# Will this change to a Trainium2 kernel pass its check?

The kernel runs 3 model parts in a row (granite350, mixerl, yuan) on the 8 cores of one Trainium2 chip. It is written with Tile and Bass and kept as a source tree under src/, which a build step joins into one file. The check builds it, runs it in the instruction-level simulator with the race detector on, and compares the outputs with a reference. The source before the change passes.

## The change

~~~diff
--- a/src/order.py
+++ b/src/order.py
@@ -30,7 +30,7 @@
     ("add", 5), ("gate", 6), ("gscale", 6), ("gscale", 7), ("hid", 6), ("gate", 7), ("yscale",), ("hid", 7), ("ygate", 0), ("yrow",), ("ygate", 1),
     ("yact", 0), ("yact", 1), ("yhid", 0), ("ygate", 2), ("yact", 2), ("yhid", 1), ("ygate", 3), ("yact", 3), ("yhid", 2), ("ygate", 4), ("yact", 4),
     ("yhid", 3), ("ygate", 5), ("yact", 5), ("yhid", 4), ("hturn", 6), ("yhid", 5), ("down", 6), ("hturn", 7), ("dsend", 6), ("down", 7),
-    ("dsend", 7), ("ydn", 0, 0), ("ydn", 0, 1), ("ydn", 1, 0), ("ydn", 1, 1), ("add", 6), ("add", 7), ("home", 2), ("yadd", 0, 0), ("show", 0),
-    ("show", 1), ("yadd", 0, 1), ("yadd", 1, 0), ("yadd", 1, 1), ("show", 2), ("show", 3), ("show", 4),
+    ("dsend", 7), ("ydn", 0, 0), ("ydn", 0, 1), ("ydn", 1, 0), ("ydn", 1, 1), ("add", 6), ("add", 7), ("home", 2), ("yadd", 0, 0), ("yhome", 0, 0), ("show", 0),
+    ("show", 1), ("yadd", 0, 1), ("yhome", 0, 1), ("yadd", 1, 0), ("yhome", 1, 0), ("yadd", 1, 1), ("yhome", 1, 1), ("show", 2), ("show", 3), ("show", 4),
 ]
 
--- a/src/outputs.py
+++ b/src/outputs.py
@@ -1,5 +1,6 @@
+from concourse import mybir
 from src.common import home
-from src.common.exchange import PIECE
+from src.common.isa import CORES
 from src.granite350.plan import OUT
 def kept(k):
     return k.t.g_yall0, k.t.g_yall1, k.t.g_yall2
@@ -12,22 +13,29 @@
         sends += [(left["y1", i], slots(m.m_yall[:, i]), m.m_y[:, i], k.y1_in) for i in range(3)]
     home.send(k, sends)
     return at
+def send_last(k, i, h, at, left):
+    home.send(k, [(left["y2", i, h], (k.t.y_yall0, k.t.y_yall1)[i][:, h], k.t.y_y[:, i, h], k.y2_in[i])])
+    return at
+SENDS = 15
 def show(k, g, at, left):
     inc = k.nc.gpsimd.sem_inc
     if g > 2:
-        k.nc.gpsimd.wait_ge(k.y2_in[g - 3], 2 * PIECE)
+        home.landed(k, [(k.y2_in[g - 3], 2)], SENDS if g == 4 else 0)
         inc(k.shown[f"y_yall{g - 3}"], 1)
         return at
     a, b = OUT[g]
-    home.landed(k, [(k.y0_in[g], b - a), *([(k.y1_in, 3)] if g == 1 else [])], 11 if g == 2 else 0)
+    home.landed(k, [(k.y0_in[g], b - a), *([(k.y1_in, 3)] if g == 1 else [])], 0)
     inc(k.shown[f"g_yall{g}"], 1)
     if g == 1:
         inc(k.shown["m_yall"], 1)
     return at
 def store(k, outs):
     tiles = lambda out: out.rearrange("(t p) d -> p t d", p=128)
-    for out, (a, b), x in ((outs[0], OUT[0], kept(k)[0]), (outs[0], OUT[1], kept(k)[1]), (outs[1], (0, 3), k.t.m_yall), (outs[0], OUT[2], kept(k)[2])):
-        k.nc.sync.dma_start(out=tiles(out)[:, a:b], in_=x[:])
-    for i, (queue, x) in enumerate(((k.nc.scalar, k.t.y_yall0), (k.nc.sync, k.t.y_yall1))):
-        queue.dma_start(out=outs[2][i * 128 : i * 128 + 128], in_=x[:].rearrange("p h r d -> p (h r d)"))
+    for arm in k.tc.SwitchCoreId([mybir.EngineType.SP], n=home.ARMS):
+        if arm.logical % CORES:
+            continue
+        for out, (a, b), x in ((outs[0], OUT[0], kept(k)[0]), (outs[0], OUT[1], kept(k)[1]), (outs[1], (0, 3), k.t.m_yall), (outs[0], OUT[2], kept(k)[2])):
+            k.nc.sync.dma_start(out=tiles(out)[:, a:b], in_=x[:])
+        for i, x in enumerate((k.t.y_yall0, k.t.y_yall1)):
+            k.nc.sync.dma_start(out=outs[2][i * 128 : i * 128 + 128], in_=x[:].rearrange("p h r d -> p (h r d)"))
 
--- a/src/schedule.py
+++ b/src/schedule.py
@@ -4,7 +4,7 @@
 from src.mixerl import channels, finish as mixer_finish, norm, plan as mixer_plan, prepare as mixer_prepare, tokens
 from src.yuan import down, fold, gate, plan as yuan_plan
 STEPS = {
-    "consts": consts.emit, "clear": consts.clear, "home": outputs.send, "show": outputs.show,
+    "consts": consts.emit, "clear": consts.clear, "home": outputs.send, "yhome": outputs.send_last, "show": outputs.show,
     "prepare": prepare.fold, "others": prepare.others, "squares": scales.squares, "scales": scales.scales,
     "turn": front.turn, "project": front.project, "rotate": front.rotate, "split": front.split,
     "peak": attend.peak, "row": attend.row, "score": attend.score, "value": attend.value, "norm": attend.norm, "mix": attend.mix,
--- a/src/yuan/down.py
+++ b/src/yuan/down.py
@@ -1,4 +1,4 @@
-from src.common import banks, exchange, parts, stream
+from src.common import banks, parts, stream
 from src.common.isa import A, P
 from src.yuan.config import BLOCKS
 def down(k, i, h, at, left):
@@ -25,8 +25,7 @@
     (pe, act, dve, pool), bank = parts.collect(k, "y", q, at, left)
     nc.vector.wait_ge(k.pe, pe)
     nc.vector.tensor_tensor(out=m.y_y[:, i, h], in0=k.banks[bank][:, 0:P], in1=m.m_y[:, i], op=A.add).then_inc(k.dve, 1)
-    banks.give(left, bank, (k.dve, dve + 1))
-    nc.gpsimd.wait_ge(k.dve, dve + 1)
-    exchange.gather(k, (m.y_yall0, m.y_yall1)[i][:, h], m.y_y[:, i, h], k.y2_in[i])
+    left["y2", i, h] = (k.dve, dve + 1)
+    banks.give(left, bank, left["y2", i, h])
     return pe, act, dve + 1, pool
 
~~~

## Review

The change moves the last exchange of the y2 tiles from exchange.gather to home.send, with stores under one core only. Which lines of src name home.send, landed, ARMS, gather, PIECE and the y2 semaphores?

~~~text
$ grep -rnE 'home\.|ARMS|gather|PIECE|y2_in|y_yall|y1_in|y0_in' src
src/main.py:17:            nc.gpsimd.wait_ge(k.sent, k.sends * exchange.PIECE)
src/outputs.py:2:from src.common.exchange import PIECE
src/outputs.py:10:    sends = [(left["y0", t], slots(kept(k)[g][:, t - a]), m.g_y[:, t], k.y0_in[g]) for t in range(a, b)]
src/outputs.py:12:        sends += [(left["y1", i], slots(m.m_yall[:, i]), m.m_y[:, i], k.y1_in) for i in range(3)]
src/outputs.py:13:    home.send(k, sends)
src/outputs.py:18:        k.nc.gpsimd.wait_ge(k.y2_in[g - 3], 2 * PIECE)
src/outputs.py:19:        inc(k.shown[f"y_yall{g - 3}"], 1)
src/outputs.py:22:    home.landed(k, [(k.y0_in[g], b - a), *([(k.y1_in, 3)] if g == 1 else [])], 11 if g == 2 else 0)
src/outputs.py:31:    for i, (queue, x) in enumerate(((k.nc.scalar, k.t.y_yall0), (k.nc.sync, k.t.y_yall1))):
src/common/parts.py:36:    nc.tensor.wait_ge(landed, exchange.PIECE * (again + 1))
src/common/kit.py:14:    k.y0_in, k.y2_in = ([nc.alloc_semaphore(f"{n}{i}") for i in range(c)] for n, c in (("y0_in", 3), ("y2_in", 2)))
src/common/kit.py:15:    k.y1_in, k.h2_in, k.yt_in = (nc.alloc_semaphore(n) for n in ("y1_in", "h2_in", "yt_in"))
src/common/kit.py:17:    k.shown = {n: tc.alloc_semaphore(f"shown {n}", fresh=True) for n in ("g_yall0", "g_yall1", "g_yall2", "m_yall", "y_yall0", "y_yall1")}
src/common/arena.py:38:YUAN_OUT = {"y_yall0": ((2, 8, 128), BF), "y_yall1": ((2, 8, 128), BF), "y_y": ((2, 2, 128), BF)}
src/common/home.py:3:ARMS = 128
src/common/home.py:8:    for arm in g.switch_core_id(n=ARMS):
src/common/home.py:11:        assert home.peer_dma_mask.bit_count() == ENGINES[rank]
src/common/home.py:14:            g.remote_dma(slots[:, rank], block, landed, k.posted, home.peer_pid, home.peer_routing_id, home.peer_dma_mask)
src/common/home.py:17:    for arm in g.switch_core_id(n=ARMS):
src/common/stream.py:1:from src.common.exchange import PIECE
src/common/stream.py:21:    return None, (landed, PIECE), None, None
src/common/exchange.py:1:PIECE, CREDIT = 16, 16
src/common/exchange.py:2:def gather(k, out, mine, landed, pattern="R p f -> S p R f", **sizes):
src/common/exchange.py:4:    assert sent.ins.remote_sem_inc() == PIECE
src/common/exchange.py:8:    assert sent.ins.remote_sem_inc() == PIECE
src/granite350/output.py:9:    exchange.gather(k, m.g_mixg[:, s], m.g_mix[:, t], k.mix_in[s])
src/granite350/output.py:17:    nc.tensor.wait_ge(k.mix_in[s], exchange.PIECE * (t // SLOTS + 1))
src/granite350/output.py:44:    exchange.gather(k, m.g_x1g[:, s], m.g_x1[:, t], k.x1_in[s])
src/granite350/plan.py:2:from src.common.home import ARMS
src/granite350/plan.py:31:    for arm in k.nc.sync.switch_core_id(n=ARMS):
src/granite350/ffn.py:6:    landed = (k.x1_in[s], exchange.PIECE * (t // SLOTS + 1))
src/granite350/ffn.py:16:    nc.tensor.wait_ge(k.x1_in[s], exchange.PIECE * (t // SLOTS + 1))
src/mixerl/tokens.py:62:    exchange.gather(k, m.m_h2g[:], m.m_h2t[:], k.h2_in)
src/mixerl/norm.py:10:    exchange.gather(k, m.m_bg[:, i], m.m_bs[:, i], k.stat_in[i])
src/mixerl/norm.py:16:    nc.vector.wait_ge(k.stat_in[i], exchange.PIECE)
src/mixerl/channels.py:26:    nc.tensor.wait_ge(k.h2_in, exchange.PIECE)
src/mixerl/channels.py:33:    nc.vector.wait_ge(k.h2_in, exchange.PIECE)
src/mixerl/finish.py:27:        exchange.gather(k, m.y_g[:], m.y_t[:], k.yt_in)
src/yuan/down.py:30:    exchange.gather(k, (m.y_yall0, m.y_yall1)[i][:, h], m.y_y[:, i, h], k.y2_in[i])
src/yuan/gate.py:7:    pe, act, dve, pool = rms.scale(k, at, sums, m.y_hr[:], 4 * EPS, (k.yt_in, exchange.PIECE))
(41 lines in all)
~~~

The grep listed the users: src/common/home.py holds send, landed and ARMS, with k.posted as one of the semaphores given to remote_dma at line 14. How do send and landed loop over the arms, and which counts do they wait for?

~~~text
$ cat -n src/common/home.py | sed -n '1,50p'
1	from concourse.replica_groups import get_cc_xor_peer_info
2	from src.common.isa import CORES
3	ARMS = 128
4	ENGINES = (16, 16, 16, 16, 8, 8, 8, 8)
5	TOTAL = sum(ENGINES)
6	def send(k, sends):
7	    g = k.nc.gpsimd
8	    for arm in g.switch_core_id(n=ARMS):
9	        rank = arm.logical % CORES
10	        home = get_cc_xor_peer_info(arm.logical, rank)
11	        assert home.peer_dma_mask.bit_count() == ENGINES[rank]
12	        for ready, slots, block, landed in sends:
13	            g.wait_ge(*ready)
14	            g.remote_dma(slots[:, rank], block, landed, k.posted, home.peer_pid, home.peer_routing_id, home.peer_dma_mask)
15	def landed(k, waits, posts):
16	    g = k.nc.gpsimd
17	    for arm in g.switch_core_id(n=ARMS):
18	        rank = arm.logical % CORES
19	        for sem, count in waits if rank == 0 else ():
20	            g.wait_ge(sem, count * TOTAL)
21	        if posts:
22	            g.wait_ge(k.posted, posts * ENGINES[rank])
~~~

The grep showed that src/main.py line 17 waits on k.sent for k.sends pieces. What stands around that wait, and how are the steps, the stores and the end of the kernel ordered?

~~~text
$ cat -n src/main.py | sed -n '1,60p'
1	from src import outputs, schedule
2	from src.common import arena, exchange, kit
3	from src.granite350 import plan as granite_plan
4	from src.mixerl import plan as mixer_plan
5	from src.yuan import plan as yuan_plan
6	def input_shard_spec():
7	    return {**granite_plan.SPEC, **mixer_plan.SPEC, **yuan_plan.SPEC}
8	def tile_stack_granite350_mixerl_yuan_kernel(tc, ins, outs):
9	    nc = tc.nc
10	    with arena.slab_of(nc):
11	        k = kit.open_kit(tc, ins)
12	        tensors = {name: x[:] for name, x in vars(k.t).items()}
13	        done = {(sem, 1): [tensors.pop(name)] for name, sem in k.shown.items()}
14	        done[k.end, 5] = [*tensors.values(), *(b[:] for b in k.banks)]
15	        with tc.tile_critical(name="layers", done=done):
16	            schedule.run(k)
17	            nc.gpsimd.wait_ge(k.sent, k.sends * exchange.PIECE)
18	            nc.gpsimd.wait_ge(k.told, k.credits * exchange.CREDIT)
19	            for engine in (nc.tensor, nc.scalar, nc.vector, nc.gpsimd, nc.sync):
20	                engine.drain().then_inc(k.end, 1)
21	        outputs.store(k, outs)
~~~

Where do the arena offsets put y_yall0, y_yall1 and y_y, and which other tiles may lie on those bytes?

~~~text
$ cat -n src/common/arena.py | sed -n '1,80p'
1	from types import SimpleNamespace
2	from src.common.isa import BANK, BF, F32, P
3	CONSTS = {
4	    "ident": ((128,), BF), "mask": ((128,), BF), "mask_t": ((2, 128), BF), "ones": ((128,), F32), "neg": ((128,), F32),
5	    "half": ((8,), F32), "onesb": ((128,), BF), "negb": ((128,), BF), "rows": ((128,), BF), "cols": ((45,), F32), "colb": ((16,), BF),
6	}
7	GRANITE_W = {"g_wo": ((8, 128), BF), "g_wgu": ((8, 512), BF), "g_wd": ((2, 1024), BF)}
8	MIXER_W = {"m_wtu": ((3, 512), BF), "m_wtd": ((4, 384), BF), "m_wup": ((8, 512), BF), "m_wdn": ((4, 1024), BF), "m_row": ((3, 128), BF), "m_vec": ((3, 128), BF)}
9	YUAN_W = {"y_w": ((8, 1376), BF), "y_wd": ((6, 2048), BF), "y_stage": ((3, 1376), BF), "y_fold": ((2, 344), F32), "y_dg": ((2, 128), BF)}
10	KEPT = {
11	    "m_bs": ((3, 6), F32), "m_bg": ((3, 8, 6), F32), "g_yall0": ((3, 1024), BF), "g_yall1": ((2, 1024), BF), "g_yall2": ((3, 1024), BF), "m_yall": ((3, 1024), BF),
12	    "g_y": ((8, 128), BF), "m_y": ((3, 128), BF), "g_part": ((3, 1024), BF), "g_parts": ((3, 8, 128), BF),
13	}
14	GRANITE_FRONT = {
15	    "g_x": ((8, 1024), BF), "g_wqkv": ((8, 256), BF), "g_gain": ((8,), BF), "g_ga": ((8,), F32), "g_cs": ((8, 2, 32), BF), "g_rstd": ((8,), F32), "g_xt": ((3, 8, 128), BF), "g_ss": ((8,), F32), "g_csr": ((3, 2, 32), F32), "g_t1": ((3, 2, 32), F32), "g_t2": ((3, 2, 32), F32),
16	    "g_qk": ((3, 192), BF), "g_q": ((8, 2, 128), BF), "g_k": ((1024,), BF), "g_v": ((8, 66), BF), "g_nmx": ((2, 2), F32),
17	    "g_nm": ((2,), BF), "g_p": ((8, 2, 128), BF), "g_rs": ((2,), F32), "g_mixn": ((128,), BF),
18	}
19	GRANITE_FFN = {
20	    "g_xs": ((8, 128), BF), "g_mix": ((8, 128), BF), "g_mixg": ((3, 8, 128), BF), "g_x1n": ((8, 128), F32), "g_x1b": ((2, 128), BF),
21	    "g_junk1": ((8, 128), BF), "g_x1": ((8, 65), F32), "g_x1g": ((3, 8, 65), F32), "g_hr": ((8,), F32), "g_cc": ((8,), F32),
22	    "g_th": ((256,), F32), "g_tmp": ((256,), F32), "g_hid": ((2, 256), BF), "g_hidt": ((2, 128), BF),
23	}
24	JUNK = {"y_w": YUAN_W["y_w"], "g_junk": ((1024,), BF)}
25	MIXER = {
26	    "m_h2g": ((8, 210), F32), "m_h": ((3, 128), F32), "m_hb": ((3, 128), BF), "m_u": ((4, 128), BF), "m_mv": ((3, 2), F32), "m_rs": ((3,), F32), "m_sh": ((3,), F32),
27	    "m_x2": ((3, 128), F32), "m_xb": ((3, 128), BF), "m_h2t": ((210,), F32), "m_hid": ((4, 384), BF), "m_srow": ((512,), BF), "m_bcol": ((4,), F32),
28	    "m_rh": ((2, 3), BF), "m_nm": ((3,), BF), "m_nrow": ((384,), BF), "m_rows": ((384,), F32), "m_junk": ((2, 128), BF), "y_t": ((130,), F32), "y_g": ((8, 130), F32),
29	    "m_parts": ((3, 8, 128), BF),
30	}
31	MIXER_PART = {"m_part": ((3, 1024), BF)}
32	MIXER_PRE = {"m_h2g": MIXER["m_h2g"], "m_pre": ((2, 384), F32)}
33	YUAN = {
34	    "y_hr": ((2,), F32), "y_r": ((2,), F32), "y_rh": ((2, 2), BF), "y_rows": ((256,), F32), "y_gh": ((3, 256), F32), "y_th": ((3, 256), F32),
35	    "y_hid": ((6, 256), BF),
36	}
37	YUAN_PARTS = {"y_part": ((4, 1024), BF), "y_parts": ((4, 8, 128), BF)}
38	YUAN_OUT = {"y_yall0": ((2, 8, 128), BF), "y_yall1": ((2, 8, 128), BF), "y_y": ((2, 2, 128), BF)}
39	LAYOUT = [
40	    ("consts", CONSTS, None), ("granite_w", GRANITE_W, None), ("mixer_w", MIXER_W, None), ("yuan_w", YUAN_W, None), ("kept", KEPT, None),
41	    ("junk", JUNK, "yuan_w"), ("front", GRANITE_FRONT, None), ("ffn", GRANITE_FFN, None), ("mixer", MIXER, "front"), ("mixer_part", MIXER_PART, "front"), ("mixer_pre", MIXER_PRE, "front"), ("yuan", {**MIXER, **YUAN}, "front"), ("yuan_out", YUAN_OUT, "front"),
42	    ("yuan_parts", YUAN_PARTS, "mixer_w"),
43	]
44	SIZE = {BF: 2, F32: 4}
45	def bytes_of(shape, dtype):
46	    n = SIZE[dtype]
47	    for d in shape:
48	        n *= d
49	    return (n + 31) // 32 * 32
50	def offsets():
51	    base, end, out = {}, 0, {}
52	    for region, tensors, on in LAYOUT:
53	        at = base[region] = end if on is None else base[on]
54	        for name, (shape, dtype) in tensors.items():
55	            out[name] = at
56	            at += bytes_of(shape, dtype)
57	        end = max(end, at)
58	    return out, end
59	def slab_of(nc):
60	    return nc.sbuf_tensor("slab", [P, offsets()[1] // 4], F32)
61	def open_slab(nc):
62	    table, size = offsets()
63	    start = nc.sbuf_base - size
64	    assert start % 32 == 0
65	    return SimpleNamespace(
66	        **{name: nc.alloc_sbuf_tensor_at(name, [P, *shape], dtype, offset=start + table[name])
67	           for name, (shape, dtype) in {name: x for _, tensors, _ in LAYOUT for name, x in tensors.items()}.items()})
68	def open_banks(nc):
69	    return [nc.alloc_psum_tensor(f"bank{i}", [P, BANK], F32) for i in range(8)]
~~~

The lines show yuan_out based on front, so y_yall0 lies on m_h2g and m_part, y_yall1 on the further bytes of these two and on m_h, and y_y on the end of m_h and on mixer tiles after it. The lines of main.py showed stores after the critical block, and waits for k.sent and k.told before the drains. In which order does src/order.py list the steps around home, ydn, yadd and show?

~~~text
$ cat -n src/order.py | sed -n '1,45p'
1	ORDER = [
2	    ("consts",), ("turn", 0, 0), ("squares", 0), ("scales", 0), ("clear", 0), ("clear", 1), ("clear", 2), ("prepare",), ("turn", 1, 1), ("clear", 3),
3	    ("project", 0), ("squares", 1), ("turn", 2, 0), ("scales", 1), ("squares", 2), ("project", 1), ("rotate", 0), ("scales", 2), ("project", 2),
4	    ("rotate", 1), ("split", 0), ("rotate", 2), ("split", 1), ("peak", 0, 0), ("others",), ("split", 2), ("diag", 0), ("row", 0), ("peak", 1, 0),
5	    ("turn", 3, 1), ("row", 1), ("peak", 2, 0), ("peak", 2, 1), ("score", 0, 0), ("row", 2), ("value", 0, 0), ("score", 1, 0), ("norm", 0),
6	    ("mix", 0), ("value", 1, 0), ("squares", 3), ("send", 0), ("score", 2, 0), ("norm", 1), ("score", 2, 1), ("mix", 1), ("scales", 3), ("mvec",),
7	    ("value", 2, 0), ("value", 2, 1), ("send", 1), ("norm", 2), ("mix", 2), ("send", 2), ("project", 3), ("rotate", 3), ("turn", 4, 0),
8	    ("squares", 4), ("split", 3), ("scales", 4), ("turn", 5, 1), ("resid", 0), ("project", 4), ("squares", 5), ("rturn", 0), ("resid", 1),
9	    ("rotate", 4), ("scales", 5), ("resid", 2), ("rturn", 1), ("turn", 6, 0), ("project", 5), ("rturn", 2), ("peak", 3, 0), ("rotate", 5),
10	    ("split", 4), ("squares", 6), ("peak", 3, 1), ("split", 5), ("scales", 6), ("turn", 7, 1), ("project", 6), ("squares", 7), ("rotate", 6),
11	    ("split", 6), ("scales", 7), ("row", 3), ("gscale", 0), ("peak", 4, 0), ("gate", 0), ("hid", 0), ("project", 7), ("gscale", 1), ("hturn", 0),
12	    ("gate", 1), ("gscale", 2), ("rotate", 7), ("down", 0), ("hid", 1), ("hturn", 1), ("gate", 2), ("dsend", 0), ("down", 1), ("hid", 2),
13	    ("hturn", 2), ("down", 2), ("dsend", 1), ("split", 7), ("score", 3, 0), ("dsend", 2), ("peak", 4, 1), ("peak", 4, 2), ("peak", 4, 3),
14	    ("score", 3, 1), ("value", 3, 0), ("row", 4), ("peak", 5, 0), ("peak", 5, 1), ("value", 3, 1), ("score", 4, 0), ("score", 4, 1), ("score", 4, 2),
15	    ("norm", 3), ("peak", 5, 2), ("value", 4, 0), ("mix", 3), ("peak", 5, 3), ("value", 4, 1), ("value", 4, 2), ("send", 3), ("norm", 4), ("row", 5),
16	    ("peak", 6, 0), ("mix", 4), ("add", 0), ("score", 5, 0), ("score", 5, 1), ("send", 4), ("mstat", 0), ("score", 5, 2), ("peak", 6, 1),
17	    ("value", 5, 0), ("mprep", 0), ("value", 5, 1), ("add", 1), ("value", 5, 2), ("mstat", 1), ("norm", 5), ("mprep", 1), ("mprep", 2), ("add", 2),
18	    ("mstat", 2), ("fold", 0, 0, 0), ("mix", 5), ("mprep", 3), ("send", 5), ("home", 0), ("peak", 6, 2), ("peak", 6, 3), ("fold", 0, 1, 1),
19	    ("diag", 1), ("row", 6), ("peak", 7, 0), ("peak", 7, 1), ("score", 6, 0), ("score", 6, 1), ("score", 6, 2), ("mcenter", 0), ("peak", 7, 2),
20	    ("value", 6, 0), ("score", 6, 3), ("value", 6, 1), ("mscale", 0), ("resid", 3), ("value", 6, 2), ("mup", 0), ("value", 6, 3), ("norm", 6),
21	    ("peak", 7, 3), ("rturn", 3), ("mcenter", 1), ("mix", 6), ("resid", 4), ("row", 7), ("mscale", 1), ("rturn", 4), ("mup", 1), ("score", 7, 0),
22	    ("mcenter", 2), ("score", 7, 1), ("score", 7, 2), ("value", 7, 0), ("mscale", 2), ("score", 7, 3), ("mup", 2), ("value", 7, 1), ("value", 7, 2),
23	    ("value", 7, 3), ("norm", 7), ("mdn",), ("mix", 7), ("resid", 5), ("fold", 1, 0, 1), ("mout",), ("rturn", 5), ("mbias",), ("fold", 1, 1, 1),
24	    ("fold", 2, 0, 0), ("send", 6), ("gate", 3), ("gscale", 3), ("fold", 2, 1, 0), ("fold", 3, 0, 0), ("send", 7), ("fold", 3, 1, 0), ("diag", 4),
25	    ("hid", 3), ("gate", 4), ("gscale", 4), ("hid", 4), ("hturn", 3), ("down", 3), ("hturn", 4), ("dsend", 3), ("down", 4), ("mcup", 0), ("mdev",),
26	    ("mcup", 1), ("dsend", 4), ("gscale", 5), ("mrow",), ("mcup", 2), ("mcor", 0), ("mcor", 1), ("mcup", 3), ("mcor", 2), ("mcor", 3), ("gate", 5),
27	    ("hid", 5), ("mcdn", 0), ("mcdn", 1), ("mcdn", 2), ("add", 3), ("add", 4), ("fold", 4, 0, 0), ("hturn", 5), ("resid", 6), ("down", 5),
28	    ("dsend", 5), ("fold", 4, 1, 1), ("rturn", 6), ("resid", 7), ("fold", 5, 0, 0), ("rturn", 7), ("madd", 0), ("fold", 5, 1, 0), ("mhand", 0),
29	    ("madd", 1), ("fold", 6, 0, 0), ("mhand", 1), ("madd", 2), ("fold", 6, 1, 0), ("diag", 7), ("home", 1), ("fold", 7, 0, 1), ("fold", 7, 1, 1),
30	    ("add", 5), ("gate", 6), ("gscale", 6), ("gscale", 7), ("hid", 6), ("gate", 7), ("yscale",), ("hid", 7), ("ygate", 0), ("yrow",), ("ygate", 1),
31	    ("yact", 0), ("yact", 1), ("yhid", 0), ("ygate", 2), ("yact", 2), ("yhid", 1), ("ygate", 3), ("yact", 3), ("yhid", 2), ("ygate", 4), ("yact", 4),
32	    ("yhid", 3), ("ygate", 5), ("yact", 5), ("yhid", 4), ("hturn", 6), ("yhid", 5), ("down", 6), ("hturn", 7), ("dsend", 6), ("down", 7),
33	    ("dsend", 7), ("ydn", 0, 0), ("ydn", 0, 1), ("ydn", 1, 0), ("ydn", 1, 1), ("add", 6), ("add", 7), ("home", 2), ("yadd", 0, 0), ("show", 0),
34	    ("show", 1), ("yadd", 0, 1), ("yadd", 1, 0), ("yadd", 1, 1), ("show", 2), ("show", 3), ("show", 4),
35	]
~~~

How do the collect and send helpers of src/common/parts.py use banks, credits and waits around yadd?

~~~text
$ cat -n src/common/parts.py | sed -n '1,60p'
1	from src.common import banks, exchange, pe as group
2	from src.common.isa import A, F, P
3	RINGS = {"g": (3, 8), "m": (3, 3), "y": (4, 4)}
4	def place(k, ring, q):
5	    slots = RINGS[ring][0]
6	    s = q % slots
7	    part, parts = getattr(k.t, f"{ring}_part"), getattr(k.t, f"{ring}_parts")
8	    return part[:, s], parts[:, s], k.parts_in[ring][s], q // slots
9	def spread(k, ring, q, at, pair, left, ready, scale=None):
10	    nc = k.nc
11	    pe, act, dve, pool = at
12	    part, parts, landed, again = place(k, ring, q)
13	    if again:
14	        ok = k.parts_ok[q % RINGS[ring][0]]
15	        nc.vector.wait_ge(ok, exchange.CREDIT * again)
16	        nc.scalar.wait_ge(ok, exchange.CREDIT * again)
17	    a, b = (k.banks[x][:] for x in pair)
18	    nc.vector.wait_ge(k.pe, ready - 1)
19	    nc.scalar.wait_ge(k.pe, ready)
20	    if scale is None:
21	        nc.vector.tensor_copy(part[:, 0:512], a).then_inc(k.dve, 1)
22	        nc.scalar.copy(part[:, 512:1024], b).then_inc(k.act, 1)
23	    else:
24	        nc.vector.tensor_scalar(out=part[:, 0:512], in0=a, scalar1=scale, scalar2=None, op0=A.mult).then_inc(k.dve, 1)
25	        nc.scalar.activation(out=part[:, 512:1024], in_=b, func=F.Copy, scale=scale).then_inc(k.act, 1)
26	    banks.give(left, pair[0], (k.dve, dve + 1))
27	    banks.give(left, pair[1], (k.act, act + 1))
28	    nc.gpsimd.wait_ge(k.dve, dve + 1)
29	    nc.gpsimd.wait_ge(k.act, act + 1)
30	    exchange.scatter(k, parts, part, landed)
31	    return pe, act + 1, dve + 1, pool
32	def collect(k, ring, q, at, left):
33	    nc = k.nc
34	    _, parts, landed, again = place(k, ring, q)
35	    bank = banks.take(k, left)
36	    nc.tensor.wait_ge(landed, exchange.PIECE * (again + 1))
37	    group.total(nc, k.banks[bank][:, 0:P], parts, k.t.ident).then_inc(k.pe, 1)
38	    left["parts read", ring, q] = (k.pe, at[0] + 1)
39	    return (at[0] + 1, at[1], at[2], at[3]), bank
40	def release(k, ring, q, left):
41	    slots, pieces = RINGS[ring]
42	    if q + slots < pieces:
43	        k.nc.gpsimd.wait_ge(*left["parts read", ring, q])
44	        exchange.credit(k, k.parts_ok[q % slots])
~~~

The grep showed a switch_core_id at line 31 of src/granite350/plan.py. How is OUT defined there, and what does that switch on the sync engine do?

~~~text
$ cat -n src/granite350/plan.py | sed -n '1,60p'
1	from src.common.columns import ROWS
2	from src.common.home import ARMS
3	from src.common.isa import CORES, P
4	ALL, QUADS = ("core_a", "core_b", "hbm"), ("core_a", "core_b")
5	SPEC = {
6	    "granite350_w_q": (None, ALL), "granite350_w_k": (None, QUADS), "granite350_w_v": (None, QUADS), "granite350_w_o": (None, ALL),
7	    "granite350_w_gate": (None, ALL), "granite350_w_up": (None, ALL), "granite350_w_down": (ALL, None), "granite350_g_m": (ALL,),
8	}
9	OUT = [(0, 3), (3, 5), (5, 8)]
10	def sources(k):
11	    g = {n[len("granite350_") :]: v for n, v in k.ins.items() if n.startswith("granite350_")}
12	    return g, lambda name: g[name].rearrange("(c p) n -> p c n", p=P)
13	def tables(k, name, a, b):
14	    return [(name, None, k.t.g_cs[:, a:b, i], sources(k)[1](n)[:, a:b]) for i, n in enumerate(("cos", "sin"))]
15	def loads(k):
16	    m = k.t
17	    g, rows = sources(k)
18	    def x(*tiles):
19	        return [(f"x{t}", None, m.g_x[:, t], g["x"][t * P : t * P + P]) for t in tiles]
20	    def row(to, name):
21	        src = k.ins[name].rearrange("(c p) -> c p", p=P)
22	        return "rows", None, m.rows[ROWS[to] : ROWS[to] + src.shape[0], :], src
23	    yield from x(0)
24	    yield "g_a", None, m.g_gain[:], g["g_a"].rearrange("(p c) -> p c", p=P)
25	    yield from tables(k, "cs0", 0, 3)
26	    for n, a, b in (("w_q", 0, 128), ("w_k", 128, 192), ("w_v", 192, 256)):
27	        yield "w_qkv", None, m.g_wqkv[:, :, a:b], g[n].rearrange("(p c) n -> p c n", p=P)
28	    yield from x(1, 2)
29	    for to, n in (("g_m", "granite350_g_m"), ("b_tu", "mixerl_b_tu0"), ("b_td", "mixerl_b_td0"), ("b_up", "mixerl_b_c0up"), ("y_g", "yuan_g_m"), ("g_c", "mixerl_g_c0"), ("b_c", "mixerl_b_c0")):
30	        yield row(to, n)
31	    for arm in k.nc.sync.switch_core_id(n=ARMS):
32	        core = arm.logical % CORES
33	        yield "xs", None, m.g_xs[:], rows("x")[:, :, core * P : core * P + P]
34	        yield "rows", None, m.rows[ROWS["g_own"] : ROWS["g_own"] + 1, :], k.ins["mixerl_g_c0"].rearrange("(c p) -> c p", p=P)[core : core + 1]
35	    yield "w_o", None, m.g_wo[:], rows("w_o")
36	    yield from x(3)
37	    for n, a in (("w_gate", 0), ("w_up", 256)):
38	        yield "w_gu", None, m.g_wgu[:, :, a : a + 256], rows(n)
39	def later(k):
40	    m = k.t
41	    g, rows = sources(k)
42	    out = tables(k, "cs1", 3, 8)
43	    out += [(f"x{t}", None, m.g_x[:, t], g["x"][t * P : t * P + P]) for t in range(4, 8)]
44	    return out + [("w_d", None, m.g_wd[:, c], rows("w_down")[:, c]) for c in range(2)]
~~~

Three sends carry 3, 5 and 3 blocks. Open hazards: posted counts, front bytes, arms of SwitchCoreId, uncopied outputs on other cores. src/main.py stores after the critical block on every core before the change, while landed makes rank 0 alone wait for landings (every rank waits for posts, where they are asked for). Which docs lines tell of core-dependent arms, remote_dma, outputs per core, or the largest semaphore value?

~~~text
$ grep -rnE 'SwitchCoreId|switch_core|remote_dma\b|core 0|output.*(core|compar)|semaphore.*(max|limit|value|bits)' docs
(library or docs, not printed)
~~~

src/schedule.py binds clear to consts.clear and others to prepare.others. Which lines of src name memset, the clear function, y_y or m_y, and any use of the semaphore posted?

~~~text
$ grep -rnE 'memset|def clear|\by_y\b|m\.m_y\b|posted|sem_inc|tile_critical|SwitchCoreId' src
src/main.py:15:        with tc.tile_critical(name="layers", done=done):
src/outputs.py:12:        sends += [(left["y1", i], slots(m.m_yall[:, i]), m.m_y[:, i], k.y1_in) for i in range(3)]
src/outputs.py:16:    inc = k.nc.gpsimd.sem_inc
src/common/kit.py:7:    k.sent, k.told, k.posted = (nc.alloc_semaphore(n) for n in ("sent", "told", "posted"))
src/common/arena.py:38:YUAN_OUT = {"y_yall0": ((2, 8, 128), BF), "y_yall1": ((2, 8, 128), BF), "y_y": ((2, 2, 128), BF)}
src/common/home.py:14:            g.remote_dma(slots[:, rank], block, landed, k.posted, home.peer_pid, home.peer_routing_id, home.peer_dma_mask)
src/common/home.py:22:            g.wait_ge(k.posted, posts * ENGINES[rank])
src/common/consts.py:6:    nc.vector.memset(t.half[:], -0.5).then_inc(k.dve, 1)
src/common/consts.py:7:    nc.vector.memset(t.ones[:], 1.0).then_inc(k.dve, 1)
src/common/consts.py:8:    nc.vector.memset(t.neg[:], FAR).then_inc(k.dve, 1)
src/common/consts.py:19:    nc.vector.memset(t.g_k[64:128, :], 0.0).then_inc(k.dve, 1)
src/common/consts.py:20:    nc.vector.memset(t.g_q[64:128], 0.0).then_inc(k.dve, 1)
src/common/consts.py:22:    nc.vector.memset(t.g_k[64:65, :], 1.0).then_inc(k.dve, 1)
src/common/consts.py:23:    nc.vector.memset(t.g_v[:, :, 64:65], 1.0).then_inc(k.dve, 1)
src/common/consts.py:26:def clear(k, i, at, left):
src/common/consts.py:27:    k.nc.vector.memset((k.t.g_yall0, k.t.g_yall1, k.t.g_yall2, k.t.m_yall)[i][:], 0.0).then_inc(k.dve, 1)
src/common/exchange.py:4:    assert sent.ins.remote_sem_inc() == PIECE
src/common/exchange.py:8:    assert sent.ins.remote_sem_inc() == PIECE
src/common/exchange.py:12:    assert given.ins.remote_sem_inc() == CREDIT
src/mixerl/finish.py:8:    nc.vector.tensor_tensor(out=m.m_y[:, i], in0=k.banks[bank][:, 0:P], in1=m.m_x2[:, i], op=A.add).then_inc(k.dve, 1)
src/mixerl/finish.py:18:    group.turn(nc, b, [m.m_y[:, i]], m.ident).then_inc(k.pe, 1)
src/mixerl/finish.py:20:    nc.scalar.activation(out=m.m_junk[:, i], in_=m.m_y[:, i], func=F.Square, scale=2.0**-4, accum_out=m.y_t[:, P + i : P + i + 1]).then_inc(k.act, 1)
src/yuan/down.py:27:    nc.vector.tensor_tensor(out=m.y_y[:, i, h], in0=k.banks[bank][:, 0:P], in1=m.m_y[:, i], op=A.add).then_inc(k.dve, 1)
src/yuan/down.py:30:    exchange.gather(k, (m.y_yall0, m.y_yall1)[i][:, h], m.y_y[:, i, h], k.y2_in[i])
~~~

consts.py line 27 clears the g_yall and m_yall tiles, none of the y_yall. In lib/concourse/tile.py, which lines handle SwitchCoreId?

~~~text
$ grep -rnE 'SwitchCoreId|switch_core_id|core_id_arms' lib/concourse/tile.py
(library or docs, not printed)
~~~

The grep in lib/concourse/tile.py pointed to lines 2623 to 2680 for SwitchCoreId. What do the Tile lines say of arms that emit nothing, engine waits, and DMA inside an arm?

~~~text
$ cat -n lib/concourse/tile.py | sed -n '2620,2690p'
(library or docs, not printed)
~~~

The lines of tile.py say that after the join of SwitchCoreId each semaphore lane stands at the highest count of any arm. docs/SKILL.md line 140 says that run_kernel, with the default check_with_sim=True, checks the outputs of the simulator against expected_outs. What do the lines there say of outputs that are never written and of the cores compared?

~~~text
$ cat -n docs/SKILL.md | sed -n '138,146p'
(library or docs, not printed)
~~~

docs/SKILL.md says unwritten output bytes read 0xFF without initial_outs, and other cores no longer store. Closed: y2_in, posted and front bytes. Still open: which cores' outputs the check compares. Does the changed kernel pass, and is a store on the home arms alone accepted?

## Verdict

1. The change sends y_y by home.send to the core of rank 0 instead of gather to all cores, and stores outputs on arms with logical % CORES equal to 0.
2. Counts: home.py lines 3 to 5 give TOTAL 4*16 + 4*8 = 96. Each y2_in receives two blocks, h = 0 and 1, and show waits for 2*TOTAL. posted: 3 + (2+3) + 3 + 4 = 15 blocks (outputs.py 10 and 12, plan.py 9), equal to SENDS; the old wait for 11 in show 2 is gone, so no wait mixes counts.
3. Order: yhome follows its yadd at the gather's old place and waits for the same k.dve value.
4. Bytes: y_yall0, y_yall1 and y_y lie on front (arena.py 41). A sender first collects y parts from all cores (parts.py 36), after their mixer work, before its write to the home core.
5. Blocking: show waits for landings on rank 0 alone; every yhome precedes show 2 in order.py. No cycle.
6. Sources: show 4 waits for posted before the drains that reach k.end.
7. Stores: at the join of SwitchCoreId each semaphore lane is raised to the highest count of any arm (tile.py 2646 to 2648); y_yall is read on rank 0 after shown.
8. Weightiest and open: the other cores no longer store, so without initial_outs their outputs read 0xFF. The old kernel left zeros from consts.py 27 there in outs[0] and outs[1], so the comparison likely takes rank 0 alone.

Forecast: passes.

## The check

~~~text
tile_stack_granite350_mixerl_yuan.py: 38 modules, 1295 lines
Relative error of output 0 in the simulator: 1.579e-03
Relative error of output 1 in the simulator: 3.446e-03
Relative error of output 2 in the simulator: 4.530e-03
1 passed
~~~

## What the pass rests on

The check printed that the changed kernel passed on all three outputs, so the open comparison of other cores did not fail it. The y2_in count in show is the likely choice to take away. Where does lib raise SemaphoreRace and state its condition?

~~~text
$ grep -rnE SemaphoreRace lib/concourse
(library or docs, not printed)
~~~

The changed kernel passed; the forecast of failure needs the detector's rule for waits met by several increments. Which docs lines describe how the detector judges semaphores and partial counts?

~~~text
$ grep -rnE 'SemaphoreRace|semaphore race|race detect' docs
(library or docs, not printed)
~~~

The docs lines did not show a rule for partial counts; the lib grep pointed to lib/concourse/race_detector.pyi line 42, a class below RaceCondition. Do the stub lines state what makes a wait a semaphore race?

~~~text
$ cat -n lib/concourse/race_detector.pyi | sed -n '1,80p'
(library or docs, not printed)
~~~

The stub gave the classes but no rule for partial counts. The wait on the home core for both halves of y_yall0 and y_yall1 is the guard chosen. With the count 1 for each, does the race detector refuse the wait, or does the store's read fail first?

The home.landed wait in show for g above 2 counts two blocks of TOTAL = 96 on y2_in, one for h = 0 and one for h = 1 from each rank, 192 in all. It guards the home core's store of y_yall0 and y_yall1, which remote writes of eight cores fill. With the count 1 the wait asks for 96, which increments of either half from several cores can reach, so nothing shows that all blocks have landed. The race detector should report a SemaphoreRace on y2_in; otherwise the store would likely race with a landing block.

~~~diff
--- a/src/outputs.py
+++ b/src/outputs.py
@@ -20,7 +20,7 @@
 def show(k, g, at, left):
     inc = k.nc.gpsimd.sem_inc
     if g > 2:
-        home.landed(k, [(k.y2_in[g - 3], 2)], SENDS if g == 4 else 0)
+        home.landed(k, [(k.y2_in[g - 3], 1)], SENDS if g == 4 else 0)
         inc(k.shown[f"y_yall{g - 3}"], 1)
         return at
     a, b = OUT[g]
~~~

Semaphore race: the build passes, and the run likely stops with SemaphoreRace on y2_in0 on core 0, because the wait for 96 of 192 can be met by increments of different blocks.

~~~text
tile_stack_granite350_mixerl_yuan.py: 38 modules, 1295 lines
E   concourse.bass_interp.WorkerRaceCondition: Worker process crashed during simulation: 1 (exit code 1)
E   Worker 1 raised bass_rust.SemaphoreRace: Pool (I-8949) waits for semaphore $140 y2_in0 >= 96, which can be met by core 5 (I-6916) (incremented it to 8), core 3 (I-6928) (incremented it to 24), core 2 (I-6925) (incremented it to 40), core 6 (I-6907) (incremented it to 48), core 4 (I-6913) (incremented it to 56), core 5 (I-7625) (incremented it to 64), core 4 (I-7622) (incremented it to 72), core 2 (I-7634) (incremented it to 88), core 6 (I-7616) (incremented it to 96) and also by core 3 (I-7637) (incremented it to 112), core 1 (I-6922) (incremented it to 128), core 1 (I-7631) (incremented it to 144), core 7 (I-6910) (incremented it to 152), core 7 (I-7619) (incremented it to 160), core 0 (I-6919) (incremented it to 176), core 0 (I-7628) (incremented it to 192): on hardware the wait may pass after either.
1 failed
~~~

## Why

In src/outputs.py, show makes the home core wait on y2_in0 and on y2_in1 for 2 * TOTAL = 192 before it increments the shown semaphore of y_yall0 or y_yall1. That count covers the h = 0 and h = 1 blocks of every core, and with it the changed kernel passed. With the count cut to 1, worker 1 raised SemaphoreRace on y2_in0 >= 96: the nine increments listed up to 96 include two from each of cores 2, 4, 5 and 6 and none from cores 0, 1 and 7; seven more lead to 192. The runs do not isolate the wait for 15 posts, the k.dve wait in send_last, the shared bytes of region front, or the stores on home arms alone. Carry away: in these runs, waiting for the increments of both halves on y2_in held, while waiting for half of that count failed as a semaphore race.

Read before the verdict: src/common/home.py:1-50, src/main.py:1-60, src/common/arena.py:1-80, src/order.py:1-45, src/common/parts.py:1-60, src/granite350/plan.py:1-60, lib/concourse/tile.py:2620-2690, docs/SKILL.md:138-146.
